# Will this change to a Trainium2 kernel pass its check?

The kernel runs 3 model parts in a row (ast, sdxl, stablelm) on the 8 cores of one Trainium2 chip. It is written with Tile and Bass and kept as a source tree under src/, which a build step joins into one file. The check builds it, runs it in the instruction-level simulator with the race detector on, and compares the outputs with a reference. The source before the change passes.

## The change

~~~diff
--- a/src/ast/attention.py
+++ b/src/ast/attention.py
@@ -1,4 +1,4 @@
-from src.ast import config as cfg, mlp
+from src.ast import config as cfg, mlp, weights
 from src.common import heads, products, qkv, rows
 from src.common.banks import Banks
 from src.common.follow import Follow
@@ -24,11 +24,13 @@
 def gather(env, i):
     Gathered(env, f"a{i}.1", cfg.COLS, cfg.GATHER_WAVES).send()
 def attend(env, i, cols):
-    source, weight = Gathered(env, f"a{i}.1", cfg.COLS, cfg.GATHER_WAVES), env.tile(f"a{i}.wqkv")
+    source = Gathered(env, f"a{i}.1", cfg.COLS, cfg.GATHER_WAVES)
+    weight = env.tile(f"a{i}.wqkv")[:].rearrange("p k j c -> p k (j c)")
     outs = [env.tile(f"a{i}.mu{u}") for u in range(3)]
     with Section(env, f"a{i}_attention") as s:
         banks = Banks(env)
         s.warm(banks.flat(3), cfg.WARM[i])
+        s.need("pe", weights.pick(s, i))
         made, columns = {}, [slice(j * PART, (j + 1) * PART) for j in range(3)]
         jobs = [Job(weight, columns[j], bank, lambda token, j=j: made.update({j: token})) for j, bank in enumerate((4, 6, 2))]
         products.run(s, banks, source.group, jobs, source.rounds(), begun=env.stream.signal)
--- a/src/ast/layer.py
+++ b/src/ast/layer.py
@@ -1,7 +1,7 @@
 from src.ast import attention, config as cfg, mlp, weights
 from src.common import consts, publish
 def loads(env):
-    parts = (("wqkv", weights.qkv), ("wof", weights.out), ("wup", weights.up), ("wdown", weights.down))
+    parts = (("wpair", weights.qkv), ("wof", weights.out), ("wup", weights.up), ("wdown", weights.down))
     return [(f"a{i}.{name}", lambda i=i, make=make: make(env, i)) for i in range(cfg.LAYERS) for name, make in parts]
 def stages(env, next_norm):
     cols = weights.Vectors(env)
--- a/src/ast/plan.py
+++ b/src/ast/plan.py
@@ -5,13 +5,14 @@
 from src.common.shapes import BF16, CORES, F32, HEAD, PART, SHARD
 FIRST_COLUMNS = cfg.LAYERS * 2 * cfg.COLS
 COLUMNS = cfg.LAYERS * (2 * cfg.COLS + 3 + cfg.HIDDEN)
-WAVES = (3, 2, 1)
+WAVES = (2, 2, 2)
 def layer(i):
     a = f"a{i}"
     before, early = (("setup", "setup"), ("a0.sum", "a0.mnorm"))[i]
     first, attn, mlp = (("setup", "a0.qkv", "a0.qkv"), ("a0.qkv", "a1.qkv", "a1.qkv"))[i]
     return [
-        Buffer(f"{a}.wqkv", [PART, cfg.COLS, 6 * HEAD], BF16, first, f"{a}.qkv"),
+        Buffer(f"{a}.wpair", [PART, cfg.COLS, 3, 3 * HEAD], BF16, first, f"{a}.qkv"),
+        Buffer(f"{a}.wqkv", [PART, cfg.COLS, 3, 2 * HEAD], BF16, before, f"{a}.qkv"),
         Buffer(f"{a}.wof", [HEAD, CORES, cfg.WIDTH], BF16, attn, f"{a}.out"),
         Buffer(f"{a}.wos", [HEAD, CORES // 2, cfg.WIDTH], BF16, attn, f"{a}.out"),
         Buffer(f"{a}.wup", [PART, cfg.COLS, cfg.HIDDEN * PART], BF16, mlp, f"{a}.up"),
--- a/src/ast/weights.py
+++ b/src/ast/weights.py
@@ -6,13 +6,12 @@
 def split(env):
     return PairSplit(env, cfg.WHOLE * HEAD)
 def qkv(env, i):
-    pair, tile, loads = split(env), env.tile(f"a{i}.wqkv"), []
-    for j, name in enumerate("kqv"):
-        view = env.ins[f"ast_w_{name}"][i].rearrange("(k p) c -> p k c", p=PART)
-        at = 2 * j * HEAD
-        loads.append((tile[:, :, at : at + HEAD], pair.mine(view)))
-        loads.append((tile[:, :, at + HEAD : at + 2 * HEAD], pair.middle(view)))
-    return loads
+    tile = env.tile(f"a{i}.wpair")
+    return [(tile[:, :, j, :], env.ins[f"ast_w_{name}"][i].rearrange("(k p) c -> p k c", p=PART)) for j, name in enumerate("kqv")]
+def pick(s, i):
+    env, pair, raw, mine = s.env, split(s.env), s.env.tile(f"a{i}.wpair"), s.env.tile(f"a{i}.wqkv")
+    s.do("dve", env.nc.vector.tensor_copy, mine[:, :, :, :HEAD], pair.mine(raw[:]))
+    return s.do("dve", env.nc.vector.tensor_copy, mine[:, :, :, HEAD:], pair.middle(raw[:]))
 def out(env, i):
     view = env.ins["ast_w_o"][i].rearrange("(j h e) c -> h e j c", h=3, e=HEAD)
     whole, middle = env.tile(f"a{i}.wof"), env.tile(f"a{i}.wos")
--- a/src/sdxl/plan.py
+++ b/src/sdxl/plan.py
@@ -38,7 +38,7 @@
         *memory(),
         *cross(),
         Buffer("s.x", [SHARD, cfg.WIDTH], F32, "s.norm", "s.sum"),
-        Buffer("s.wqkv", [PART, cfg.COLS, 3 * cfg.MINE], BF16, "a1.qkv", "s.qkv"),
+        Buffer("s.wqkv", [PART, cfg.COLS, 3 * cfg.MINE], BF16, "a1.up", "s.qkv"),
         Buffer("s.wof", [PART, CORES, cfg.WIDTH], BF16, "s.qkv", "s.out"),
         Buffer("s.wos", [HEAD, CORES // 2, cfg.WIDTH], BF16, "s.qkv", "s.out"),
         Buffer("s.wgate", [PART, cfg.COLS, cfg.HIDDEN * PART], BF16, "s.out", "s.up"),
~~~

## Review

The change loads whole three-head weights into wpair and copies each core's share into wqkv on the vector engine. The first question is which lines of src/ mention wqkv, WAVES, PairSplit or the functions mine and middle.

~~~text
$ grep -rnE 'wqkv|WAVES|PairSplit|def mine|def middle|weights\.|\.wpair' src
src/main.py:41:        s_cols, l_cols = sdxl_weights.Vectors(env), stablelm_weights.Vectors(env)
src/sdxl/config.py:11:GATHER_WAVES = 5
src/sdxl/layer.py:5:        ("s.wckv", lambda: weights.cross_memory(env)),
src/sdxl/layer.py:6:        ("s.wqkv", lambda: weights.qkv(env)),
src/sdxl/layer.py:7:        ("s.wof", lambda: weights.out(env)),
src/sdxl/layer.py:8:        *((f"s.w{n}", lambda n=n: weights.plain(env, n)) for n in ("cq", "co", "gate", "up", "down")),
src/sdxl/mlp.py:10:from src.sdxl.plan import WAVES
src/sdxl/mlp.py:12:    columns = Gathered(env, "s.2", cfg.COLS, cfg.GATHER_WAVES)
src/sdxl/mlp.py:15:    Gathered(env, "s.2", cfg.COLS, cfg.GATHER_WAVES).send()
src/sdxl/mlp.py:17:    source, shares = Gathered(env, "s.2", cfg.COLS, cfg.GATHER_WAVES), Shares(env, "s", WAVES)
src/sdxl/mlp.py:31:    Shares(env, "s", WAVES).send()
src/sdxl/mlp.py:33:    Shares(env, "s", WAVES).add(env.tile("s.x")[:], env.tile("s.bdown")[:], follow, warm=(cfg.WARM_SUM, cfg.WARM_NORM))
src/sdxl/plan.py:7:WAVES = (4, 3, 2, 1)
src/sdxl/plan.py:41:        Buffer("s.wqkv", [PART, cfg.COLS, 3 * cfg.MINE], BF16, "a1.qkv", "s.qkv"),
src/sdxl/plan.py:48:        *gathered.buffers("s.1", cfg.COLS, cfg.GATHER_WAVES, SHARD, "a1.sum", "s.qkv", "a1.mnorm"),
src/sdxl/plan.py:53:        *gathered.buffers("s.2", cfg.COLS, cfg.GATHER_WAVES, SHARD, "s.cout", "s.up", "s.cross"),
src/sdxl/plan.py:55:        *shares.buffers("s", WAVES, "s.mnorm", "s.sum"),
src/sdxl/attention.py:13:    columns, (x, y) = Gathered(env, "s.1", cfg.COLS, cfg.GATHER_WAVES), before
src/sdxl/attention.py:16:    Gathered(env, "s.1", cfg.COLS, cfg.GATHER_WAVES).send()
src/sdxl/attention.py:18:    source, weight = Gathered(env, "s.1", cfg.COLS, cfg.GATHER_WAVES), env.tile("s.wqkv")
src/sdxl/weights.py:2:from src.common.heads import PairSplit
src/sdxl/weights.py:8:    pair = PairSplit(env, cfg.WHOLE * HEAD)
src/sdxl/weights.py:15:    tile = env.tile("s.wqkv")
src/common/gathered.py:20:    def mine(self, k):
src/common/heads.py:25:class PairSplit:
src/common/heads.py:28:    def mine(self, view):
src/common/heads.py:31:    def middle(self, view):
src/ast/config.py:8:GATHER_WAVES = 3
src/ast/layer.py:4:    parts = (("wqkv", weights.qkv), ("wof", weights.out), ("wup", weights.up), ("wdown", weights.down))
src/ast/layer.py:7:    cols = weights.Vectors(env)
src/ast/mlp.py:2:from src.ast.plan import WAVES
src/ast/mlp.py:12:    columns = Gathered(env, f"a{i}.2", cfg.COLS, cfg.GATHER_WAVES)
src/ast/mlp.py:16:    Gathered(env, f"a{i}.2", cfg.COLS, cfg.GATHER_WAVES).send()
src/ast/mlp.py:18:    source, shares = Gathered(env, f"a{i}.2", cfg.COLS, cfg.GATHER_WAVES), Shares(env, f"a{i}", WAVES)
src/ast/mlp.py:31:    Shares(env, f"a{i}", WAVES).send()
src/ast/mlp.py:33:    Shares(env, f"a{i}", WAVES).add(env.tile("a.x")[:], env.tile("a.bdown")[:, i, :], follow, warm=(cfg.WARM_SUM, cfg.WARM_NORM))
src/ast/plan.py:8:WAVES = (3, 2, 1)
src/ast/plan.py:14:        Buffer(f"{a}.wqkv", [PART, cfg.COLS, 6 * HEAD], BF16, first, f"{a}.qkv"),
src/ast/plan.py:20:        *gathered.buffers(f"{a}.1", cfg.COLS, cfg.GATHER_WAVES, SHARD, before, f"{a}.qkv", early),
src/ast/plan.py:25:        *gathered.buffers(f"{a}.2", cfg.COLS, cfg.GATHER_WAVES, SHARD, f"{a}.out", f"{a}.up", f"{a}.qkv"),
(56 lines in all)
~~~

Which files lie under src/, so that the placement, the queue and the section code can be found afterwards?

~~~text
$ wc -l src/*
     1 src/NAME
    63 src/ast/attention.py
    22 src/ast/config.py
    25 src/ast/layer.py
    33 src/ast/mlp.py
    40 src/ast/plan.py
    46 src/ast/weights.py
   206 src/build.py
    64 src/common/arena.py
    19 src/common/banks.py
    35 src/common/columns.py
    24 src/common/consts.py
    14 src/common/env.py
    44 src/common/exchange.py
    53 src/common/follow.py
    30 src/common/gathered.py
    42 src/common/heads.py
    20 src/common/matmul.py
    42 src/common/mlp.py
    46 src/common/norm.py
    28 src/common/products.py
     4 src/common/project.py
     9 src/common/publish.py
    34 src/common/qkv.py
    22 src/common/rows.py
    70 src/common/section.py
    18 src/common/shapes.py
    54 src/common/shares.py
    32 src/common/softmax.py
    18 src/common/stream.py
   100 src/common/units.py
    47 src/main.py
    16 src/schedule.py
    54 src/sdxl/attention.py
    22 src/sdxl/config.py
    84 src/sdxl/cross.py
    33 src/sdxl/layer.py
    29 src/sdxl/memory.py
    33 src/sdxl/mlp.py
    58 src/sdxl/plan.py
    36 src/sdxl/weights.py
    56 src/stablelm/attention.py
    88 src/stablelm/causal.py
    16 src/stablelm/config.py
    15 src/stablelm/layer.py
    40 src/stablelm/plan.py
    62 src/stablelm/project.py
    48 src/stablelm/rotary.py
    19 src/stablelm/weights.py
  2014 total
~~~

The list showed arena.py, section.py and stream.py under src/common, and the earlier grep put WAVES of the ast plan in src/ast/mlp.py lines 18, 31 and 33. How does arena.py place a Buffer, and what do its first and last stages mean?

~~~text
$ cat -n src/common/arena.py | sed -n '1,64p'
1	from src.common.shapes import F32
2	ALIGN = 64
3	class Buffer:
4	    def __init__(self, name, shape, dtype, first, last):
5	        self.name, self.shape, self.dtype = name, shape, dtype
6	        self.first, self.last = first, last
7	        size = 4 if dtype == F32 else 2
8	        for n in shape[1:]:
9	            size *= n
10	        self.bytes = -(-size // ALIGN) * ALIGN
11	        self.offset = None
12	def place(buffers, stages):
13	    number = {s: i for i, s in enumerate(stages)}
14	    spans = {b.name: (number[b.first], number[b.last]) for b in buffers}
15	    length = {name: hi - lo for name, (lo, hi) in spans.items()}
16	    orders = (
17	        lambda b: (-length[b.name], -b.bytes),
18	        lambda b: (-b.bytes, -length[b.name]),
19	        lambda b: -b.bytes * (length[b.name] + 1),
20	        lambda b: (length[b.name] < len(stages) // 2, -b.bytes),
21	        lambda b: (length[b.name] < len(stages) // 2, spans[b.name][0], -b.bytes),
22	        lambda b: (length[b.name] < len(stages) // 4, -b.bytes, spans[b.name][0]),
23	    )
24	    key = min(orders, key=lambda key: fit(sorted(buffers, key=key), spans))
25	    return fit(sorted(buffers, key=key), spans)
26	def fit(ordered, spans):
27	    done, top = [], 0
28	    for b in ordered:
29	        lo, hi = spans[b.name]
30	        busy = sorted((o.offset, o.offset + o.bytes) for o in done if spans[o.name][0] <= hi and lo <= spans[o.name][1])
31	        at = 0
32	        for start, end in busy:
33	            if at + b.bytes <= start:
34	                break
35	            at = max(at, end)
36	        b.offset = at
37	        done.append(b)
38	        top = max(top, at + b.bytes)
39	    return top
40	class Arena:
41	    def __init__(self, tc, stack, buffers, stages, limit):
42	        used = place(buffers, stages)
43	        assert used <= limit, f"SBUF plan takes {used} of {limit} bytes per partition"
44	        self.used, self.buffers, self.live = used, {b.name: b for b in buffers}, {}
45	        assert len(self.buffers) == len(buffers)
46	        self.by_tensor, self.turn = {}, dict.fromkeys(GROUPS, 0)
47	        self.pool = stack.enter_context(tc.sbuf_pool(name="arena", bufs=1))
48	        self.psum_pool = stack.enter_context(tc.psum_pool(name="banks", bufs=1))
49	    def known(self, tile):
50	        self.by_tensor[tile[:].tensor.name] = tile
51	        return tile
52	    def tile(self, name):
53	        if name not in self.live:
54	            b = self.buffers[name]
55	            self.live[name] = self.known(self.pool.tile(b.shape, b.dtype, name=name.replace(".", "_"), offset=b.offset))
56	        return self.live[name]
57	    def banks(self, first, shape, dtype=F32):
58	        return self.known(self.psum_pool.tile(shape, dtype, name=f"bank{first}", offset=first * BANK_BYTES))
59	    def psum(self, group, shape, dtype=F32):
60	        firsts = GROUPS[group]
61	        self.turn[group] += 1
62	        return self.banks(firsts[self.turn[group] % len(firsts)], shape, dtype)
63	BANK_BYTES = 2048
64	GROUPS = {"wide": (0, 2), "one": (4, 5, 6, 7)}
~~~

The lines showed that place spaces Buffers by inclusive stage spans with a first-fit. They left open where a load is issued relative to the stages. Which engine queue does stream.py put each load on, and what does its signal count?

~~~text
$ cat -n src/common/stream.py | sed -n '1,18p'
1	RING = 8
2	class Stream:
3	    def __init__(self, env):
4	        self.env, self.turn, self.signals = env, 0, 0
5	        self.ring = [env.tc.alloc_semaphore(f"stream{i}") for i in range(RING)]
6	        self.go = env.tc.alloc_semaphore("stream_go")
7	    def signal(self):
8	        self.env.nc.tensor.sem_inc(self.go, 1)
9	        self.signals += 1
10	    def load(self, name, loads, behind):
11	        queue, arrived = self.env.nc.sync, self.ring[self.turn % RING]
12	        self.turn += 1
13	        tiles = {view.tensor.name: self.env.arena.by_tensor[view.tensor.name] for view, _ in loads}
14	        with self.env.tc.tile_critical(name="load_" + name, done={(arrived, 16 * len(loads)): [t[:] for t in tiles.values()]}):
15	            if behind:
16	                queue.wait_ge(self.go, behind)
17	            for view, source in loads:
18	                queue.dma_start(out=view, in_=source).then_inc(arrived, 16)
~~~

The arena lines did not show how an engine waits. How does section.py implement do, need, warm and the ordering between engines, and on what memory does it add dependencies?

~~~text
$ cat -n src/common/section.py | sed -n '1,70p'
1	ENGINES = ("pe", "act", "dve", "pool")
2	class Token:
3	    def __init__(self, engine, value):
4	        self.engine, self.value = engine, value
5	class Semaphores:
6	    def __init__(self, env, sets=2):
7	        self.sets = [{e: env.tc.alloc_semaphore(f"section{i}_{e}") for e in ENGINES} for i in range(sets)]
8	        self.turn = 0
9	    def take(self):
10	        self.turn += 1
11	        return self.sets[self.turn % len(self.sets)]
12	class Section:
13	    def __init__(self, env, name):
14	        self.env, self.name, self.sems = env, name, env.semaphores.take()
15	        nc = env.nc
16	        self.queues = {"pe": nc.tensor, "act": nc.scalar, "dve": nc.vector, "pool": nc.gpsimd}
17	        self.count, self.seen, self.tiles = dict.fromkeys(ENGINES, 0), {}, {}
18	        self.last = {e: {} for e in ENGINES}
19	        self.open = {e: set() for e in ENGINES}
20	    def __enter__(self):
21	        self.done = {}
22	        self.body = self.env.tc.tile_critical(name=self.name, done=self.done)
23	        self.body.__enter__()
24	        return self
25	    def __exit__(self, *error):
26	        assert error[0] or not any(self.open.values()), f"{self.name}: the last matmul does not count"
27	        for engine in ENGINES:
28	            for name, value in self.last[engine].items():
29	                self.done.setdefault((self.sems[engine], value), []).append(self.tiles[name][:])
30	            if self.count[engine]:
31	                self.done.setdefault((self.sems[engine], self.count[engine]), [])
32	        return self.body.__exit__(*error)
33	    def need(self, engine, *tokens):
34	        for token in tokens:
35	            if token is not None and self.seen.get((engine, token.engine), 0) < token.value:
36	                self.queues[engine].wait_ge(self.sems[token.engine], token.value)
37	                self.seen[engine, token.engine] = token.value
38	    def touch(self, engine, aps):
39	        for ap in aps:
40	            name = getattr(getattr(ap, "tensor", None), "name", None)
41	            if name in self.env.arena.by_tensor:
42	                self.tiles[name] = self.env.arena.by_tensor[name]
43	                self.open[engine].add(name)
44	    def mark(self, engine, instruction):
45	        instruction.then_inc(self.sems[engine], 1)
46	        self.count[engine] += 1
47	        for name in self.open[engine]:
48	            self.last[engine][name] = self.count[engine]
49	        self.open[engine].clear()
50	        return Token(engine, self.count[engine])
51	    def do(self, engine, call, *args, needs=(), **kwargs):
52	        if engine == "pool" and self.count[engine]:
53	            needs = (*needs, Token(engine, self.count[engine]))
54	        self.need(engine, *needs)
55	        self.touch(engine, (*args, *kwargs.values()))
56	        return self.mark(engine, call(*args, **kwargs))
57	    def matmul(self, out, lhs, rhs, start=True, stop=True, needs=(), mark=False):
58	        self.need("pe", *needs)
59	        self.touch("pe", (out, lhs, rhs))
60	        instruction = self.env.nc.tensor.matmul(out, lhsT=lhs, rhs=rhs, start=start, stop=stop)
61	        return self.mark("pe", instruction) if mark else None
62	    def accumulate(self, out, pairs, needs=(), start=True, stop=True, mark=True):
63	        last, token = len(pairs) - 1, None
64	        for i, (lhs, rhs) in enumerate(pairs):
65	            token = self.matmul(out, lhs, rhs, start and i == 0, stop and i == last, needs if i == 0 else (), mark and i == last)
66	        return token
67	    def warm(self, out, count, needs=()):
68	        zeros = self.env.tile("zeros")
69	        for i in range(count):
70	            self.matmul(out, zeros[:, : out.shape[0]], zeros[:, : out.shape[1]], needs=needs, mark=i == count - 1)
~~~

Section.do marks each call on its own engine and touch records tiles by tensor name; need makes an engine wait on a token. How does heads.py define mine and middle, and does the slice they take suit a four-dimensional on-chip view?

~~~text
$ cat -n src/common/heads.py | sed -n '1,42p'
1	from concourse import bass
2	from src.common.arena import Buffer
3	from src.common.shapes import BF16, CORES, HEAD, PART, SHARD, TOKENS
4	SLOTS = 4
5	HALF = SHARD // 2
6	UNIT = CORES * HALF
7	UNITS = 5
8	SCALE = 0.125
9	LOW, HIGH = slice(0, HEAD), slice(HEAD, PART)
10	def buffers(first, last):
11	    return [
12	        Buffer("q", [PART, UNITS, UNIT], BF16, first, last),
13	        Buffer("k", [PART, SLOTS, TOKENS], BF16, first, last),
14	        Buffer("v", [PART, TOKENS // PART, SLOTS, PART], BF16, first, last),
15	        *(Buffer(f"vt{i}", [PART, TOKENS], BF16, first, last) for i in (0, 1)),
16	    ]
17	def prepare(s):
18	    tile, memset = s.env.tile, s.env.nc.vector.memset
19	    zero = s.do("dve", memset, tile("k")[HEAD:], 0.0)
20	    s.do("dve", memset, tile("k")[HEAD : HEAD + 1], 1.0, needs=(zero,))
21	    s.do("dve", memset, tile("q")[HEAD:], 0.0)
22	    s.do("dve", memset, tile("v")[:, :, :, HEAD:], 1.0)
23	def clear_maxima(env):
24	    env.nc.vector.memset(env.tile("q")[HEAD : HEAD + 1], 0.0)
25	class PairSplit:
26	    def __init__(self, env, whole):
27	        self.env, self.whole = env, whole
28	    def mine(self, view):
29	        at = self.env.odd * (self.whole + HEAD)
30	        return view[..., bass.ds(at, self.whole)]
31	    def middle(self, view):
32	        return view[..., self.whole : self.whole + HEAD]
33	def turn_values(env, vt, slots, cuts):
34	    rows = vt.shape[0]
35	    turned = env.arena.psum("one", [PART, len(cuts), rows], BF16)
36	    for b, (at, size) in enumerate(cuts):
37	        env.nc.tensor.transpose(turned[:size, b, :], vt[:, at : at + size], env.tile("ident")[:rows, :rows])
38	    whole = sum(size == cuts[0][1] for _, size in cuts)
39	    for parts, part in ((cuts[0][1], slice(0, whole)), (cuts[-1][1], slice(whole, len(cuts)))):
40	        if part.start < part.stop:
41	            src = turned[:parts, part, :].rearrange("p b (n e) -> p b n e", e=HEAD)
42	            env.nc.vector.tensor_copy(env.tile("v")[:parts, part, slots, :HEAD], src)
~~~

WAVES of the ast plan feeds Shares. How does shares.py use the waves for its splits and buffers, and does (2, 2, 2) hold to any assumption such as strictly falling wave sizes?

~~~text
$ cat -n src/common/shares.py | sed -n '1,54p'
1	from src.common.arena import Buffer
2	from src.common.banks import Banks
3	from src.common.section import Section
4	from src.common.shapes import ALU, BF16, CORES, PART, SHARD
5	PER_BANK = 4
6	def buffers(tag, waves, first, last):
7	    return [
8	        b
9	        for i, n in enumerate(waves)
10	        for b in (
11	            Buffer(f"{tag}.part{i}", [PART, CORES, n, SHARD], BF16, first, last),
12	            Buffer(f"{tag}.shares{i}", [PART, CORES * n * SHARD], BF16, first, last),
13	        )
14	    ]
15	class Shares:
16	    def __init__(self, env, tag, waves):
17	        self.env, self.tag, self.waves = env, tag, waves
18	        self.parts = [env.tile(f"{tag}.part{i}") for i in range(len(waves))]
19	        self.shares = [env.tile(f"{tag}.shares{i}") for i in range(len(waves))]
20	    def part(self, c):
21	        for tile, n in zip(self.parts, self.waves):
22	            if c < n:
23	                return tile[:, :, c, :]
24	            c -= n
25	    def wave(self, c):
26	        return next(i for i in range(len(self.waves)) if c < sum(self.waves[: i + 1]))
27	    def send(self):
28	        flat, waves = "p s c t -> p s (c t)", []
29	        for dst, src in zip(self.shares, self.parts):
30	            waves.append([(dst[:].rearrange("p (s f) -> p s f", s=CORES), src[:].rearrange(flat))])
31	        self.env.exchange.swap(waves)
32	    def add(self, x, bias, follow, warm):
33	        env = self.env
34	        with Section(env, f"{self.tag}_sum") as s:
35	            banks, at, bank = Banks(env), 0, 0
36	            follow.begin(s, banks)
37	            s.warm(banks.flat(0), warm[0])
38	            for tile, n in zip(self.shares, self.waves):
39	                for first in range(0, n, PER_BANK):
40	                    count = min(PER_BANK, n - first)
41	                    width = count * PART
42	                    out, here = banks.flat(bank)[:, :width], x[:, at : at + width]
43	                    s.matmul(out, env.tile("ones")[:1, :], bias[:, at : at + width], stop=False)
44	                    for j in range(count):
45	                        starts = [(r * n + first + j) * SHARD for r in (CORES - 1, *range(CORES - 1))]
46	                        pairs = [(tile[:, start : min(start + PART, tile.shape[1])], env.tile("ident")[:]) for start in starts]
47	                        for i, (lhs, rhs) in enumerate(pairs):
48	                            last = i == CORES - 1 and j == count - 1
49	                            made = s.matmul(out[: lhs.shape[1], j * PART : (j + 1) * PART], lhs, rhs, False, last, mark=last)
50	                    token = s.do("dve", env.nc.vector.tensor_tensor, out=here, in0=here, in1=out[:SHARD], op=ALU.add, needs=(made,))
51	                    follow.added(at, width, token)
52	                    at, bank = at + width, bank + 1
53	            s.warm(banks.flat(7), warm[1])
54	            follow.end()
~~~

The placement depends on stage numbers. What are the stages of schedule.py in order, and when are loads issued and with which value of behind?

~~~text
$ cat -n src/schedule.py | sed -n '1,16p'
1	STAGES = (
2	    ["setup", "a0.norm", "a.vectors", "a0.qkv", "a0.attn", "s.vectors", "l.vectors", "a0.out", "a0.mnorm", "a0.up", "a0.down", "s.columns", "a0.sum"]
3	    + ["a1.norm", "s.memory", "a1.qkv", "a1.attn", "a1.out", "a1.mnorm", "a1.up", "a1.down", "a1.sum"]
4	    + ["s.norm", "s.heads", "l.tables", "s.qkv", "s.attn", "s.out", "a.publish", "s.cross", "s.cout", "s.mnorm", "s.up", "s.down", "s.sum"]
5	    + ["l.norm", "s.publish", "l.qkv", "l.attn", "l.out", "l.end"]
6	)
7	FIRST, LAST = STAGES[0], STAGES[-1]
8	def run(env, work, loads):
9	    assert set(work) == set(STAGES), set(work) ^ set(STAGES)
10	    for stage in STAGES:
11	        before = env.stream.signals
12	        with env.nc.named_scope(stage):
13	            work[stage]()
14	            for name, make in loads:
15	                if env.arena.buffers[name].first == stage:
16	                    env.stream.load(name.replace(".", "_"), make(), env.stream.signals if env.stream.signals > before else 0)
~~~

PairSplit.mine slices with env.odd, now on the vector engine. Does qkv.py read such a dynamic slice, and on which engine, so that a vector-engine copy through env.odd can be judged?

~~~text
$ cat -n src/common/qkv.py | sed -n '1,34p'
1	from src.common.gathered import GROUP
2	from src.common.heads import HALF, SCALE
3	from src.common.products import pair, wide
4	from src.common.shapes import ACT, ALU, HEAD, PART, SHARD, TOKENS
5	def key(s, banks, bank, rows, slot, made, bias=None):
6	    out = wide(s.env.tile("k")[:HEAD, slot, :])
7	    return evacuate(s, out, pair(banks, bank, rows), bias, made)
8	def evacuate(s, out, src, bias, *needs):
9	    if bias is None:
10	        return s.do("act", s.env.nc.scalar.copy, out, src, needs=needs)
11	    return s.do("act", s.env.nc.scalar.activation, out, src, ACT.Identity, bias=bias, needs=needs)
12	def query(s, banks, bank, rows, unit, half, made, bias=None):
13	    env = s.env
14	    out = env.tile("q")[:HEAD, unit, :].rearrange("p (g r t) -> p g r t", r=GROUP, t=HALF)
15	    src = pair(banks, bank, rows).rearrange("p g (r t) -> p g r t", t=SHARD)
16	    src = env.columns(src, env.odd * HALF, HALF) if half is None else src[..., half * HALF : (half + 1) * HALF]
17	    if bias is None:
18	        return s.do("dve", env.nc.vector.tensor_scalar_mul, out, src, SCALE, needs=(made,))
19	    return s.do("dve", env.nc.vector.tensor_scalar, out=out, in0=src, scalar1=bias, scalar2=SCALE, op0=ALU.add, op1=ALU.mult, needs=(made,))
20	def value(s, banks, bank, rows, slots, made, vt, spare, bias=None, between=lambda: None):
21	    env, half = s.env, TOKENS // PART // 2
22	    flat = evacuate(s, wide(vt[:rows, :]), pair(banks, bank, slice(0, rows)), bias, made)
23	    banks.release(bank, 2, flat)
24	    between()
25	    tokens = []
26	    for i, bank in enumerate(spare):
27	        out = banks.flat(bank)[:, : half * rows].rearrange("p (b n) -> p b n", n=rows)
28	        for b in range(half):
29	            at = (i * half + b) * PART
30	            turned = s.matmul(out[:, b, :], vt[:rows, at : at + PART], env.tile("ident")[:rows, :rows], needs=(flat, *banks.needs(bank)), mark=b == half - 1)
31	        dst = env.tile("v")[:, i * half : (i + 1) * half, slots, :HEAD]
32	        tokens.append(s.do("act", env.nc.scalar.copy, dst, out.rearrange("p b (n e) -> p b n e", e=HEAD), needs=(turned,)))
33	        banks.release(bank, 1, tokens[-1])
34	    return tokens
~~~

Lines 16 to 18 of qkv.py read odd on nc.vector. To weigh memory, which values do the size constants hold and which l. Buffers exist?

~~~text
$ grep -rnE 'Buffer\(f?"l\.|^(TOKENS|SHARD|HEAD|CORES|PART|GROUP|LAYERS|HIDDEN|WINDOW|EARLIEST|MINE|HALF|KEYS|BUFS|HEAD, .*|CORES, .*|PART, .*)\b|^(WIDTH|COLS|WHOLE)\b.*[0-9]{3}' src
src/sdxl/config.py:2:WIDTH = 1280
src/sdxl/config.py:8:MINE = (WHOLE + 1) * HEAD
src/sdxl/config.py:9:HIDDEN = 5120 // CORES // PART
src/common/units.py:4:BUFS = 2
src/common/gathered.py:3:GROUP = 4
src/common/shapes.py:2:CORES = 8
src/common/shapes.py:3:PART = 128
src/common/shapes.py:4:TOKENS = 768
src/common/shapes.py:5:SHARD = TOKENS // CORES
src/common/shapes.py:6:HEAD = 64
src/common/heads.py:5:HALF = SHARD // 2
src/ast/config.py:2:LAYERS = 2
src/ast/config.py:3:WIDTH = 768
src/ast/config.py:6:HIDDEN = 3072 // CORES // PART
src/stablelm/config.py:2:WIDTH = 2048
src/stablelm/config.py:4:TOKENS = 320
src/stablelm/config.py:7:MINE = HEADS * HEAD
src/stablelm/plan.py:8:EARLIEST = -min(start for _, _, start in MEETINGS)
src/stablelm/plan.py:9:WINDOW = EARLIEST + max(start for _, _, start in MEETINGS)
src/stablelm/plan.py:12:        Buffer("l.angles", [PART, 2, len(ROWS), cfg.TURNED // 2], BF16, "l.vectors", "l.tables"),
src/stablelm/plan.py:13:        Buffer("l.turned", [cfg.TURNED // 2, 2, cfg.TOKENS], BF16, "l.tables", "l.tables"),
src/stablelm/plan.py:14:        Buffer("l.raw", [PART, 2 * PART + 2], F32, "l.vectors", "l.tables"),
src/stablelm/plan.py:15:        Buffer("l.masks", [PART, 2, PART], F32, "l.vectors", "l.tables"),
src/stablelm/plan.py:16:        Buffer("l.pick", [cfg.TURNED // 2, PART], BF16, "l.tables", "l.tables"),
src/stablelm/plan.py:17:        Buffer("l.rotate", [PART, PART], BF16, "l.tables", "l.qkv"),
src/stablelm/plan.py:18:        Buffer("l.mask", [PART, 2, PART], BF16, "l.tables", "l.qkv"),
src/stablelm/plan.py:19:        Buffer("l.odd.raw", [SHARD, WINDOW + PART], F32, "l.vectors", "l.tables"),
src/stablelm/plan.py:20:        Buffer("l.odd", [SHARD, WINDOW + PART], BF16, "l.tables", "l.out"),
src/stablelm/plan.py:21:        Buffer("l.cos", [PART, cfg.TOKENS], BF16, "l.tables", "l.qkv"),
src/stablelm/plan.py:22:        Buffer("l.sin", [PART, cfg.TOKENS], BF16, "l.tables", "l.qkv"),
src/stablelm/plan.py:28:        Buffer("l.n", [SHARD, cfg.WIDTH], BF16, "s.sum", "l.norm"),
src/stablelm/plan.py:30:        Buffer("l.back", [SHARD, CORES, cfg.MINE], BF16, "s.sum", "l.out"),
src/stablelm/plan.py:31:        Buffer("l.wqkv", [PART, cfg.COLS, 3 * cfg.MINE], BF16, "s.up", "l.qkv"),
src/stablelm/plan.py:32:        Buffer("l.wo", [PART, cfg.COLS, cfg.MINE], BF16, "s.up", "l.out"),
src/stablelm/plan.py:33:        *(Buffer(f"l.flat{i}", [PART, cfg.TOKENS], BF16, "l.qkv", "l.qkv") for i in range(4)),
src/stablelm/plan.py:34:        *(Buffer(f"l.{n}{i}", [PART, cfg.TOKENS], BF16, "l.qkv", "l.qkv") for i in range(4) for n in ("straight", "crossed")),
src/stablelm/plan.py:35:        Buffer("l.qbias", [PART, 2], F32, "l.tables", "l.qkv"),
src/stablelm/plan.py:36:        *(Buffer(f"l.m{i}", [PART, cfg.TOKENS], BF16, "l.qkv", "l.out") for i in range(cfg.MINE // PART)),
src/stablelm/plan.py:37:        *(Buffer(f"l.mall{i}", [PART, CORES, cfg.TOKENS], BF16, "s.sum", "l.out") for i in range(cfg.MINE // PART)),
src/stablelm/plan.py:38:        *(Buffer(f"l.y{b}", [PART, cfg.MINE], BF16, "l.out", "l.end") for b, _ in enumerate(ROWS)),
(41 lines in all)
~~~

Section and stream rely on tile_critical with a done map. Which pages say on which engine a tile_critical waits and what done means?

~~~text
$ grep -rnE 'tile_critical.*(done|wait|engine)|done=|done\b.*tile_critical|register.*(SBUF|engine).*(vector|tensor_copy|dynamic)' docs
(library or docs, not printed)
~~~

The grep pointed to docs/trainium-docs/programming-models/02-tile.md lines 118 to 160 on critical sections with done. What waits for earlier work, and what is required of reads and writes inside the body?

~~~text
$ cat -n docs/trainium-docs/programming-models/02-tile.md | sed -n '116,172p'
(library or docs, not printed)
~~~

The page showed that, with done=, each body instruction waits for earlier work on its tensors, that the body's increments on a listed semaphore wait for the previous section's count, and that body order is the kernel's. Open remains the exact arena top, since no look printed every Buffer size. Does the changed kernel pass the check?

## Verdict

1. The change loads all three heads into wpair, copies one core's two heads into wqkv on nc.vector, makes the ast waves (2, 2, 2) and loads s.wqkv at a1.up.
2. Lost wait: PE's first read of wqkv formerly waited for the DMA. Now Tile makes the copies wait for the load (02-tile.md line 153), and need("pe", ...) waits for dve 2, after both increments, ahead of products.run. The copies write disjoint halves; touch records both tiles, so done covers reuse.
3. Dynamic slice: odd * 128 plus 64 stays within 192 elements; qkv.py lines 16 to 19 already read such a view on nc.vector. Column order matches the old 2 * j * HEAD layout.
4. Ring: the load adds 48 and lists 48; Tile counts listed semaphores and holds later increments (line 157).
5. Waves: part, send and add derive from WAVES; the sum uses banks 0 to 2, 256 columns each.
6. Memory weighs most: wpair takes 6 * 9 * 64 * 2 = 6912 bytes per partition and layer, wqkv 4608. Spans are inclusive, so live tiles do not share bytes. The large sdxl weights next to s.wqkv in the diff (wof, wos, wgate) span s.qkv to s.out and s.out to s.up, away from these tiles. The exact first-fit top stays open but is likely below the limit. Likely outcome: it passes.

Forecast: passes.

## The check

~~~text
tile_stack_ast_sdxl_stablelm.py: 46 modules, 1853 lines
Relative error of output 0 in the simulator: 3.863e-03
Relative error of output 1 in the simulator: 4.690e-03
Relative error of output 2 in the simulator: 4.702e-03
1 passed
~~~

## What the pass rests on

The check passed, so the assert on the open arena total did not fire. The safety rests most on PE's need for the second copy's token. Does gathered.py give PE any other wait through rounds and group that follows the vector copies?

~~~text
$ cat -n src/common/gathered.py | sed -n '1,30p'
1	from src.common.arena import Buffer
2	from src.common.shapes import BF16, CORES, PART
3	GROUP = 4
4	def buffers(tag, cols, waves, sent, first, last, free):
5	    size = cols // waves
6	    return [
7	        b
8	        for i in range(waves)
9	        for b in (
10	            Buffer(f"{tag}.hs{i}", [PART, size, sent], BF16, first, last),
11	            Buffer(f"{tag}.h{i}", [PART, CORES, size, sent], BF16, free, last),
12	        )
13	    ]
14	class Gathered:
15	    def __init__(self, env, tag, cols, waves):
16	        self.env, self.size, self.waves = env, cols // waves, waves
17	        assert self.size * waves == cols
18	        self.sent = [env.tile(f"{tag}.hs{i}") for i in range(waves)]
19	        self.every = [env.tile(f"{tag}.h{i}") for i in range(waves)]
20	    def mine(self, k):
21	        return self.sent[k // self.size][:, k % self.size, :]
22	    def send(self):
23	        flat = "p r k t -> p r (k t)", "p k t -> p (k t)"
24	        self.env.exchange.gather([(dst[:].rearrange(flat[0]), src[:].rearrange(flat[1])) for dst, src in zip(self.every, self.sent)])
25	    def rounds(self):
26	        return [range(at, at + self.size) for at in range(0, self.size * self.waves, self.size)]
27	    def tokens(self, k, cores, t=slice(None)):
28	        return self.every[k // self.size][:, cores, k % self.size, t]
29	    def group(self, k, i):
30	        return self.tokens(k, slice(i * GROUP, (i + 1) * GROUP))
~~~

For PE's other waits, banks.py is the other place a token may come from. Does Banks.needs give a vector token for banks 4 and 5 at the section's start?

~~~text
$ cat -n src/common/banks.py | sed -n '1,19p'
1	from src.common.shapes import F32, PART
2	TILES = ((0, 2), (2, 2), (4, 2), (6, 2))
3	COLUMNS = 512
4	class Banks:
5	    def __init__(self, env):
6	        self.tiles = [(first, count, env.arena.banks(first, [PART, count, COLUMNS], F32)) for first, count in TILES]
7	        self.free = [()] * 8
8	    def view(self, bank, count=1):
9	        for first, n, tile in self.tiles:
10	            if first <= bank and bank + count <= first + n:
11	                return tile[:, bank - first : bank - first + count, :]
12	        raise AssertionError((bank, count))
13	    def flat(self, bank):
14	        return self.view(bank)[:, 0, :]
15	    def needs(self, bank, count=1):
16	        return [token for i in range(bank, bank + count) for token in self.free[i]]
17	    def release(self, bank, count, *tokens):
18	        for i in range(bank, bank + count):
19	            self.free[i] = tokens
~~~

The lines showed that Banks.free starts empty and that Gathered.group reads the received tiles without a section token, so neither gives PE a token of the vector copies. Does the kernel fail when PE's wait alone is taken away?

s.need("pe", weights.pick(s, i)) makes PE wait for the second vector copy before its first matmul reads a0.wqkv or a1.wqkv. Tile adds no waits between instructions of one section's body, Banks.free starts empty, and the gather arrivals do not depend on the copies. With the copies kept but the wait gone, nothing orders the copies' writes with PE's reads of the same bytes. The race detector should report a write and a read of wqkv; if the read comes first in time, the check of unwritten bytes is likely to speak instead.

~~~diff
--- a/src/ast/attention.py
+++ b/src/ast/attention.py
@@ -30,7 +30,7 @@
     with Section(env, f"a{i}_attention") as s:
         banks = Banks(env)
         s.warm(banks.flat(3), cfg.WARM[i])
-        s.need("pe", weights.pick(s, i))
+        weights.pick(s, i)
         made, columns = {}, [slice(j * PART, (j + 1) * PART) for j in range(3)]
         jobs = [Job(weight, columns[j], bank, lambda token, j=j: made.update({j: token})) for j, bank in enumerate((4, 6, 2))]
         products.run(s, banks, source.group, jobs, source.rounds(), begun=env.stream.signal)
~~~

The build should succeed and the simulator should stop with a RaceCondition on a0_wqkv or a1_wqkv between a vector tensor_copy and a PE matmul in the attention section; an uninitialized read is the less likely outcome.

~~~text
tile_stack_ast_sdxl_stablelm.py: 46 modules, 1853 lines
E   concourse.bass_interp.WorkerRaceCondition: Worker process crashed during simulation: 1 (exit code 1), 2 (exit code 1), 4 (exit code 1), 5 (exit code 1), 6 (exit code 1), 8 (exit code 1)
E   Worker 1 raised bass_rust.RaceCondition: Single-core race (core 0)
E   READ(a0_wqkv_242) without proper synchronization with prior op WRITE(a0_wqkv_242) which is DVE instruction #24, but this READ is only synchronized with DVE instructions through #19.
E   Prior Instruction I-264 : DVE TensorCopy wait:S[stream0]>=48 out=[dt.bfloat16@a0_wqkv_242_set:[[2304, 128], [128, 18], [1, 64]]] in=[dt.bfloat16@a0_wpair_206_set:R[DVE_tmp_20405][[3456, 128], [192, 18], [1, 64]]]  update:S[section0_dve]++1 layer=timed_kernel/a0.qkv
E   Current Instruction I-266 :  PE Matmult wait:S[DMAHOSTGEN1_88]>=16 out=[dt.float32@bank4_250_set:[[1024, 128], [1, 384]]] in=[dt.bfloat16@a0_1_h0_133_set:[[1536, 128], [192, 4], [1, 96]], dt.bfloat16@a0_wqkv_242_set:[[2304, 128], [1, 128]]] start_tensor_calc=True stop_tensor_calc=False tile_size=(128, 128) tile_position=(0, 0)  layer=timed_kernel/a0.qkv
E   Prior WRITE AP: PhysicalAccessPattern(ap=[[2304, 128], [128, 18], [1, 64]], offset=0, dtype=dt.bfloat16, dynamic_ap_info=None, memref='a0_wqkv_242', memsetref='a0_wqkv_242_set', shape_register=None, bass_ap=None)
E   Current READ AP: PhysicalAccessPattern(ap=[[2304, 128], [1, 128]], offset=0, dtype=dt.bfloat16, dynamic_ap_info=None, memref='a0_wqkv_242', memsetref='a0_wqkv_242_set', shape_register=None, bass_ap=None)
E   Shadow view of prior WRITE:89
E   Shadow view of current READ:118
E   Prior Instruction Traceback:
E     File "test_sim_stack_ast_sdxl_stablelm.py", line 1161, in test_tile_stack_ast_sdxl_stablelm
E       _rtest()
E     File "test_sim_stack_ast_sdxl_stablelm.py", line 867, in test_tile_stack_ast_sdxl_stablelm
E       _ret = tile_stack_ast_sdxl_stablelm_kernel(tc, ins, outs)
E     File "src/main.py:47, in tile_stack_ast_sdxl_stablelm_kernel
E       schedule__run(env, work, [*ast_layer__loads(env), *sdxl_layer__loads(env), *stablelm_layer__loads(env)])
E     File "src/schedule.py:13, in schedule__run
E       work[stage]()
E     File "src/ast/layer.py:17, in <lambda>
E       work[f"a{i}.{name}"] = lambda i=i, stage=stage: stage(env, i, cols)
E     File "src/ast/attention.py:33, in ast_attention__attend
E       ast_weights__pick(s, i)
E     File "src/ast/weights.py:13, in ast_weights__pick
E       s.do("dve", env.nc.vector.tensor_copy, mine[:, :, :, :common_shapes__HEAD], pair.mine(raw[:]))
E     File "src/common/section.py:56, in do
E       return self.mark(engine, call(*args, **kwargs))
E   Current Instruction Traceback:
E     File "test_sim_stack_ast_sdxl_stablelm.py", line 1161, in test_tile_stack_ast_sdxl_stablelm
E       _rtest()
E     File "test_sim_stack_ast_sdxl_stablelm.py", line 867, in test_tile_stack_ast_sdxl_stablelm
E       _ret = tile_stack_ast_sdxl_stablelm_kernel(tc, ins, outs)
E     File "src/main.py:47, in tile_stack_ast_sdxl_stablelm_kernel
E       schedule__run(env, work, [*ast_layer__loads(env), *sdxl_layer__loads(env), *stablelm_layer__loads(env)])
E     File "src/schedule.py:13, in schedule__run
E       work[stage]()
E     File "src/ast/layer.py:17, in <lambda>
E       work[f"a{i}.{name}"] = lambda i=i, stage=stage: stage(env, i, cols)
E     File "src/ast/attention.py:36, in ast_attention__attend
E       common_products__run(s, banks, source.group, jobs, source.rounds(), begun=env.stream.signal)
E     File "src/common/products.py:18, in common_products__run
...
E     File "src/common/section.py:60, in matmul
E       instruction = self.env.nc.tensor.matmul(out, lhsT=lhs, rhs=rhs, start=start, stop=stop)
E   caused by RuntimeError: in instruction I-266: OpDebugInfo(OpDebugInfoData { op_name: None, tensorizer_id: None, filename: Some("tile_stack_ast_sdxl_stablelm.py"), lineno: Some(147), bass_funcname: Some("common_section__Section.matmul"), kernel_name: Some("test_tile_stack_ast_sdxl_stablelm:timed_kernel/a0.qkv"), 
E   (The other workers' errors are in this exception's `raised`, and on stderr.)
1 failed
~~~

## Why

In src/ast/attention.py, s.need("pe", weights.pick(s, i)) makes PE wait for the second vector copy's count before products.run reads wqkv. With that wait the check passed. With the copies kept and the wait gone, it stopped with a RaceCondition: PE's read of a0_wqkv was synchronized with DVE through #19, while the first copy, which writes that tile, was DVE #24. That copy itself waited for stream0 at 48, the load of wpair; PE's matmul showed a wait on DMAHOSTGEN1_88. The runs do not isolate layer a1, the waves (2, 2, 2), the later load of s.wqkv or the memory placement.

In these runs, PE's reads of wqkv held where they were ordered behind its writes, by load or by copy, and failed where the copies stayed but that order was removed.

Read before the verdict: src/common/arena.py:1-64, src/common/stream.py:1-18, src/common/section.py:1-70, src/common/heads.py:1-42, src/common/shares.py:1-54, src/schedule.py:1-16, src/common/qkv.py:1-34, docs/trainium-docs/programming-models/02-tile.md:116-172.
